# Will this change to a Trainium2 kernel pass its check?

The kernel runs 3 model parts in a row (whispe, codegen350, persimmon) on the 8 cores of one Trainium2 chip. It is written with Tile and Bass and kept as a source tree under src/, which a build step joins into one file. The check builds it, runs it in the instruction-level simulator with the race detector on, and compares the outputs with a reference. The source before the change passes.

## The change

~~~diff
--- a/src/codegen350/loads.py
+++ b/src/codegen350/loads.py
@@ -1,5 +1,5 @@
 from src.common.stream import by_chunk, chunked, gated
-BEHIND = {8: "r_mix0", 10: "r_mix1"}
+BEHIND = {8: ("sent_m", 1), 11: ("sent_m", 2)}
 def loads(K):
     m, w = K.mem, lambda n: K.ins["codegen350_" + n]
     wu, wd = by_chunk(w("w_up")), w("w_down").rearrange("(k p) n -> p k n", p=128)
--- a/src/codegen350/order.py
+++ b/src/codegen350/order.py
@@ -15,14 +15,16 @@
     heads(K, 0)
     K.pool.wait_ge(*quadnorm.arrived(K, 4))
     before.deal(K, 2)
-    fuse.chunk(K, 2)
+    for k in (2, 3):
+        fuse.chunk(K, k)
     heads(K, 1)
     before_out.send(K, 0)
     before_out.send(K, 1)
-    fuse.upper(K, 3)
+    for k in (4, 5):
+        fuse.upper(K, k)
     ffn.up(K, 1, 0)
     ffn.gelu(K, 1, 0)
-    for k in (4, 5):
+    for k in (6, 7):
         fuse.upper(K, k)
     K.pe.wait_ge(S.rr, 4)
     K.pe.wait_ge(S.ev, 6)
@@ -34,7 +36,7 @@
     K.act.preload_act_table_set("exp_and_others")
     K.pe.wait_ge(S.ve, 2)
     scores.maxima_row(K, HEADS, 3, 1, on_dve=True)
-    for k in (3, 4, 5):
+    for k in (4, 5, 6, 7):
         fuse.lower(K, k)
     ffn.hidden(K, 1, 0, 0)
     qkv.wait_heads(K)
@@ -60,14 +62,12 @@
     scores.maxima_row(K, HEADS, 4, 0, on_dve=True)
     softmax.piece(K, HEADS, 4, 0, 0)
     softmax.piece(K, HEADS, 4, 0, 1)
-    fuse.chunk(K, 6)
     before_out.add(K, 2)
     K.pool.wait_ge(S.r_p[3][1], exchange.HERE)
     before_out.send(K, 2)
     softmax.values(K, HEADS, 4, 0, 0)
     softmax.values(K, HEADS, 4, 0, 1)
     ffn.mixed(K, 0)
-    fuse.chunk(K, 7)
     ffn.hidden(K, 0, 0, 0)
     ffn.hidden(K, 0, 0, 1)
     out.add(K, 1)
--- a/src/common/exchange.py
+++ b/src/common/exchange.py
@@ -11,9 +11,9 @@
 def _send(K, dst, src, arrival, sent, **pattern):
     K.pool.remote_dma_broadcast_einops(dst, src, remote_sem=arrival, local_sem=sent, **pattern)
 def gather(K, dst, src, arrival):
-    _send(K, dst, src, arrival, K.sem.sent, repeat="R p f -> S p R f")
+    _send(K, dst, src, arrival, K.sem.sent_h, repeat="R p f -> S p R f")
 def deal_tokens(K, dst, src, arrival):
-    _send(K, dst, src, arrival, K.sem.sent, rearrange="R (S p) T c -> S (T p) R c")
+    _send(K, dst, src, arrival, K.sem.sent_m, rearrange="R (S p) T c -> S (T p) R c")
 def deal_rows(K, dst, src, arrival, sent):
     _send(K, dst, src, arrival, sent, rearrange="R (S p) T f -> S (R p) T f")
 def place_rows(K, dst, src, arrival):
--- a/src/common/sems.py
+++ b/src/common/sems.py
@@ -11,7 +11,7 @@
     rq sw t2 r1 rr vt vtt ve
     sq fa fu bc br be bs bu
     f3 y3
-    sent sent_p0 sent_p1 sent_y got0 got0b got1 got20 got21 got22 got23 fin
+    sent sent_m sent_h sent_p0 sent_p1 sent_y got0 got0b got1 got20 got21 got22 got23 fin
 """.split()
 REMOTE = """
     hello
--- a/src/common/stream.py
+++ b/src/common/stream.py
@@ -1,4 +1,4 @@
-from src.common.exchange import HERE
+from src.common.exchange import SENT
 from src.common.sems import RING
 def stream(K, first, loads, depth=RING):
     ring = K.sem.ring
@@ -11,8 +11,8 @@
             K.sp.wait_ge(ring[(k - depth) % RING], 16 * ((k - depth) // RING + 1))
         K.sp.dma_start(out=dst, in_=src).then_inc(ring[k % RING], 16)
 def gated(K, loads, behind):
-    for at, name in behind.items():
-        loads[at] = (*loads[at], (getattr(K.sem, name), HERE))
+    for at, (name, sends) in behind.items():
+        loads[at] = (*loads[at], (getattr(K.sem, name), SENT * sends))
     return loads
 def landed(K, k):
     return K.sem.ring[k % RING], 16 * (k // RING + 1)
--- a/src/persimmon/config.py
+++ b/src/persimmon/config.py
@@ -3,10 +3,9 @@
 NAME = "persimmon_"
 CHUNKS, TILES, PIECES = 8, 8, 4
 DOWN = (2, 3, 4, 5, 6, 7, 0, 1)
-WD = [(k, n) for n in range(4) for k in (2, 4, 6, 0)]
 BLOCK = 5
 TILE0 = 20
-LOADS = [*(f"wu{c + 8 * f}" for c in range(8) for f in range(2)), *(f"wd{k}{n}" for k, n in WD), "bd"]
+LOADS = [*(f"wu{c + 8 * f}" for c in range(8) for f in range(2)), *(f"wd{k}{n}" for k in DOWN for n in range(2)), "bd"]
 def load(name):
     return len(FIRST) + len(SECOND) + LOADS.index(name)
 
--- a/src/persimmon/ffn.py
+++ b/src/persimmon/ffn.py
@@ -25,14 +25,12 @@
         K.dve.wait_ge(S.dn, 20)
     split = r.rearrange("q (s T p) -> q s T p", T=2, s=8)
     K.dve.tensor_tensor(out=halves_first(hid(K)[:, m, :]), in0=split, in1=split, op=ALU.mult).then_inc(S.sq, 1)
-def wait_weights(K, n, T, half):
-    if T == 0:
-        for k in DOWN[4 * half : 4 * half + 4 : 2]:
-            K.pe.wait_ge(*landed(K, load(f"wd{k}{n}")))
 def down_first(K, n, T):
     if (n, T) == (0, 0):
         K.pe.wait_ge(K.sem.sq, 6)
-    wait_weights(K, n, T, 0)
+        for k in DOWN[:4]:
+            for half in range(2):
+                K.pe.wait_ge(*landed(K, load(f"wd{k}{half}")))
     ffn.down(K, BLOCK, n, T, terms(K)[:4], stop=False)
 def terms(K):
     return [(hid(K)[:, k, :], K.mem.wd3[:, k, :]) for k in DOWN]
@@ -40,7 +38,9 @@
     S, mem = K.sem, K.mem
     if (n, T) == (0, 0):
         K.pe.wait_ge(S.sq, 8)
-    wait_weights(K, n, T, 1)
+        for k in DOWN[4:]:
+            for half in range(2):
+                K.pe.wait_ge(*landed(K, load(f"wd{k}{half}")))
     ffn.down(K, BLOCK, n, T, terms(K)[4:], start=False)
     part = mem.part[:].rearrange("p T a c -> p T (a c)")
     sent = [(S.sent_p0, 96), (S.sent_p1, 64)] if n == 0 else []
--- a/src/persimmon/loads.py
+++ b/src/persimmon/loads.py
@@ -1,15 +1,18 @@
-from src.common.kit import quarter, row
+from src.common.kit import row
 from src.common.stream import gated
-from src.persimmon.config import WD
-BEHIND = {1: "r_h0", 6: "r_h4", 19: "r_h5"}
+from src.persimmon.config import DOWN
+BEHIND = {2: ("sent_h", 1), 9: ("sent_p1", 2), 13: ("sent_h", 4), 17: ("sent_h", 5), 28: ("sent_h", 6)}
 def loads(K):
     S, m, w = K.sem, K.mem, lambda n: K.ins["persimmon_" + n]
     wu = w("w_up").rearrange("(f j p u) n -> p (f j) u n", f=2, j=4, u=2)
     wd = w("w_down").rearrange("(k p) n -> p k n", p=128)
-    gates = {0: [(S.fu, 8)], 2: [(S.q, 9), (S.tab, 1)], 4: [(S.q, 9)], 6: [(S.zp, 3)]}
+    gates = {0: [(S.fu, 8)], 1: [(S.fu, 8)], 2: [(S.q, 9), (S.tab, 1)], 3: [(S.q, 9)], 4: [(S.q, 9)], 5: [(S.q, 9)]}
     out = [
         *[(m.wu3[:, c], wu[:, c // 2, c % 2]) for low in range(8) for c in (low, low + 8)],
-        *[(m.wd3[:, k : k + 2, quarter(n, 512)], wd[:, k : k + 2, quarter(n, 512)], *gates[k]) for k, n in WD],
+        *[
+            (m.wd3[:, k, cols], wd[:, k, cols], *gates.get(k, [(S.zp, 3)]))
+            for k in DOWN for cols in (slice(0, 1024), slice(1024, 2048))
+        ],
         (m.bd3[:], row(w("b_down")), (S.dn, 12)),
     ]
     return gated(K, out, BEHIND)
--- a/src/schedule.py
+++ b/src/schedule.py
@@ -28,7 +28,9 @@
     landed_rows(K, K.sp, (0, 1), K.sem.got0)
 def finish(K):
     S = K.sem
-    K.pool.wait_ge(S.sent, 15 * SENT)
+    K.pool.wait_ge(S.sent, 6 * SENT)
+    K.pool.wait_ge(S.sent_m, 3 * SENT)
+    K.pool.wait_ge(S.sent_h, 6 * SENT)
     K.pool.wait_ge(S.sent_y, 9 * 8)
     K.pool.wait_ge(S.sent_p0, 6 * SENT)
     K.pool.wait_ge(S.sent_p1, 4 * SENT)
~~~

## Review

The diff splits the semaphore sent into sent, sent_m and sent_h, and makes stream gates wait on the sender's own count instead of arrivals. This search, from the names in the exchange.py and stream.py hunks, asks: who increments and who waits on each of these semaphores, where are SENT and HERE set, and who still uses sent?

~~~text
$ grep -rnE '\bsent\b|sent_[mhp]|\bgather\(|deal_tokens\(|deal_rows\(|place_rows\(|SENT|\bHERE =|BEHIND|gated\(' src
src/schedule.py:5:from src.common.exchange import SENT
src/schedule.py:31:    K.pool.wait_ge(S.sent, 15 * SENT)
src/schedule.py:33:    K.pool.wait_ge(S.sent_p0, 6 * SENT)
src/schedule.py:34:    K.pool.wait_ge(S.sent_p1, 4 * SENT)
src/common/stream.py:13:def gated(K, loads, behind):
src/common/fold.py:22:    place_rows(K, dst, K.mem.y[:, f, :], K.sem.r_y[f])
src/common/quadnorm.py:44:    gather(K, m.every[:, slot], m.hT[:, q, :], S.r_h[q])
src/common/ffn.py:29:def keep(K, i, n, T, dst, sent=()):
src/common/ffn.py:32:    for gate in sent:
src/common/ffn.py:36:def deal(K, i, n, dst, src, arrival, sent):
src/common/ffn.py:40:    deal_rows(K, dst, src, arrival, sent)
src/common/exchange.py:4:HERE, PLACED, SENT = 16, 64, 16
src/common/exchange.py:6:    K.pool.remote_sem_update_broadcast(K.sem.hello, K.sem.sent, bir_kernel_barrier=CORES)
src/common/exchange.py:10:    K.pool.remote_sem_update_broadcast(sem, K.sem.sent)
src/common/exchange.py:11:def _send(K, dst, src, arrival, sent, **pattern):
src/common/exchange.py:12:    K.pool.remote_dma_broadcast_einops(dst, src, remote_sem=arrival, local_sem=sent, **pattern)
src/common/exchange.py:13:def gather(K, dst, src, arrival):
src/common/exchange.py:14:    _send(K, dst, src, arrival, K.sem.sent, repeat="R p f -> S p R f")
src/common/exchange.py:15:def deal_tokens(K, dst, src, arrival):
src/common/exchange.py:16:    _send(K, dst, src, arrival, K.sem.sent, rearrange="R (S p) T c -> S (T p) R c")
src/common/exchange.py:17:def deal_rows(K, dst, src, arrival, sent):
src/common/exchange.py:18:    _send(K, dst, src, arrival, sent, rearrange="R (S p) T f -> S (R p) T f")
src/common/exchange.py:19:def place_rows(K, dst, src, arrival):
src/common/sems.py:14:    sent sent_p0 sent_p1 sent_y got0 got0b got1 got20 got21 got22 got23 fin
src/whispe/ffn.py:34:    sent = [(S.sent_p0, 32)] if b == 2 and n == 0 else []
src/whispe/ffn.py:35:    ffn.keep(K, b, n, T, mem.part[:, b % 2, T, 512 * n : 512 * n + 512], sent)
src/whispe/ffn.py:38:    ffn.deal(K, b, n, mem.pe[:, b, :, half], mem.part[:, b % 2, :, half], S.r_p[b][n], (S.sent_p0, S.sent_p1)[b % 2])
src/whispe/oproj.py:11:    deal_tokens(K, m.mixg[:, b], m.mix[:, b], S.r_mix[b])
src/persimmon/ffn.py:46:    sent = [(S.sent_p0, 96), (S.sent_p1, 64)] if n == 0 else []
src/persimmon/ffn.py:48:    ffn.keep(K, BLOCK, n, T, part[:, T, cols], sent)
src/persimmon/ffn.py:54:        deal_rows(K, landing(K, n), part[:, :, cols], S.r_l[n], S.sent)
src/persimmon/loads.py:4:BEHIND = {1: "r_h0", 6: "r_h4", 19: "r_h5"}
src/persimmon/loads.py:15:    return gated(K, out, BEHIND)
src/persimmon/out.py:32:    place_rows(K, K.y2[n][:, :], K.mem.y3[:, n, :], K.sem.r_z[n])
src/codegen350/ffn.py:49:    sent = [((S.sent_p0, 64), (S.sent_p1, 32))[b]] if n == 0 else []
src/codegen350/ffn.py:50:    ffn.keep(K, i, n, T, mem.part[:, b, T, 512 * n : 512 * n + 512], sent)
src/codegen350/ffn.py:53:    ffn.deal(K, i, n, mem.pe[:, b, :, half], mem.part[:, b, :, half], S.r_p[i][n], (S.sent_p0, S.sent_p1)[b])
src/codegen350/loads.py:2:BEHIND = {8: "r_mix0", 10: "r_mix1"}
src/codegen350/loads.py:12:    return gated(K, out, BEHIND)
~~~

The search shows gather called at quadnorm.py:44, deal_tokens at whispe/oproj.py:11, and final waits on sent, sent_p0 and sent_p1 at schedule.py:31, 33 and 34. From that hit at quadnorm.py:44, this read asks: what must be ordered before each gather?

~~~text
$ cat -n src/common/quadnorm.py | sed -n '1,60p'
1	from src.common.exchange import HERE, gather
2	from src.common.kit import ALU, BF, EPS
3	def chain_bank(K, q):
4	    return K.mem.bank(7 if q in (0, 2) else 6)
5	def read(K, q, src):
6	    S, st, mv = K.sem, K.mem.stat[:, q, :], K.mem.mv[:, q, :]
7	    K.settle(K.dve.bn_stats(out=st, in_=src))
8	    K.settle(K.dve.bn_aggr(out=mv, in_=st))
9	    K.dve.scalar_tensor_tensor(out=mv[:, 1:2], in0=mv[:, 0:1], scalar=mv[:, 0:1], in1=mv[:, 1:2], op0=ALU.mult, op1=ALU.add).then_inc(S.cmb, 1)
10	def combine(K, q):
11	    S, m = K.sem, K.mem
12	    K.pe.wait_ge(S.cmb, q + 1)
13	    K.pe.matmul(chain_bank(K, q)[:, 256:258], lhsT=m.quad[:].rearrange("k j t -> k (j t)"), rhs=m.mv[:, q, :], start=True, stop=True).then_inc(S.cmo, 1)
14	def finish(K, q, src, gain=None, bias=None, tables=None):
15	    S, m = K.sem, K.mem
16	    mom = chain_bank(K, q)[:, 256:258]
17	    cent, out, var, rstd = m.cent[:, q % 2, :], m.hq[:, q % 2, :], m.var[:, q : q + 1], m.rstd[:, q : q + 1]
18	    K.dve.wait_ge(S.cmo, q + 1)
19	    K.settle(K.dve.tensor_scalar(out=var, in0=mom[:, 0:1], scalar1=mom[:, 0:1], scalar2=mom[:, 1:2], op0=ALU.mult, op1=ALU.subtract))
20	    K.dve.tensor_scalar(out=var, in0=var, scalar1=-1.0, scalar2=EPS, op0=ALU.mult, op1=ALU.add).then_inc(S.vr, 1)
21	    K.pool.wait_ge(S.vr, q + 1)
22	    K.pool.tensor_tensor(out=rstd, in0=var, in1=m.half[:], op=ALU.pow).then_inc(S.pw, 1)
23	    if gain is not None:
24	        if tables:
25	            K.dve.wait_ge(*tables)
26	        K.settle(K.dve.scalar_tensor_tensor(out=cent, in0=src, scalar=mom[:, 0:1], in1=gain, op0=ALU.subtract, op1=ALU.mult))
27	    K.dve.wait_ge(S.pw, q + 1)
28	    if q >= 2:
29	        K.dve.wait_ge(S.tq, q - 1)
30	    if gain is not None:
31	        K.dve.scalar_tensor_tensor(out=out, in0=cent, scalar=rstd, in1=bias, op0=ALU.mult, op1=ALU.add).then_inc(S.hq, 1)
32	    else:
33	        K.dve.tensor_scalar(out=out, in0=src, scalar1=mom[:, 0:1], scalar2=rstd, op0=ALU.subtract, op1=ALU.mult).then_inc(S.hq, 1)
34	def turn(K, q, slot):
35	    S, m = K.sem, K.mem
36	    out = chain_bank(K, q).bitcast(BF)[:, 640:896]
37	    K.pe.wait_ge(S.hq, q + 1)
38	    for u in range(2):
39	        t = K.pe.transpose(out[:, 128 * u : 128 * u + 128], m.hq[:, q % 2, u:256:2], m.ident[:])
40	    t.then_inc(S.tq, 1)
41	    K.act.wait_ge(S.tq, q + 1)
42	    K.act.copy(out=m.hT[:, q, :], in_=out).then_inc(S.hs, 1)
43	    K.pool.wait_ge(S.hs, q + 1)
44	    gather(K, m.every[:, slot], m.hT[:, q, :], S.r_h[q])
45	def gathered(K, slot, c):
46	    j, u = divmod(c, 2)
47	    at = 32 * (4 * u + j)
48	    return K.mem.every[:, slot, :, at : at + 32]
49	def arrived(K, q):
50	    return K.sem.r_h[q], HERE
~~~

The search shows final counts at schedule.py:31, 33 and 34; the diff replaces the one at line 31 (15 sends on sent) by 6 on sent, 3 on sent_m and 6 on sent_h. This read asks: in what order does schedule.py run the three blocks, in which order are the loads joined into one stream, and what does finish do after its waits?

~~~text
$ cat -n src/schedule.py | sed -n '1,70p'
1	from src.codegen350 import config as second
2	from src.codegen350 import loads as second_loads
3	from src.codegen350 import order as codegen350
4	from src.common import consts, quadnorm, stream, vectors
5	from src.common.exchange import SENT
6	from src.common.outputs import landed_rows, store
7	from src.persimmon import config as third
8	from src.persimmon import loads as third_loads
9	from src.persimmon import order as persimmon
10	from src.persimmon.out import landed_on
11	from src.whispe import config as first
12	from src.whispe import loads as first_loads
13	from src.whispe import order as whispe
14	def prelude(K):
15	    consts.first_vectors(K)
16	    consts.units(K)
17	    consts.masks(K)
18	def weights(K):
19	    stream.stream(K, 0, first_loads.first_loads(K))
20	    whispe_weights = first_loads.loads(K)
21	    stream.stream(K, first.load("wo0"), whispe_weights[:2])
22	    vectors.small_loads(K)
23	    stream.stream(K, first.load("wo2"), whispe_weights[2:])
24	    stream.stream(K, first.load("xq0"), first_loads.own_tokens(K))
25	    stream.stream(K, second.load("wq"), second_loads.loads(K))
26	    stream.stream(K, third.load("wu0"), third_loads.loads(K))
27	    K.sp.wait_ge(*quadnorm.arrived(K, 5))
28	    landed_rows(K, K.sp, (0, 1), K.sem.got0)
29	def finish(K):
30	    S = K.sem
31	    K.pool.wait_ge(S.sent, 15 * SENT)
32	    K.pool.wait_ge(S.sent_y, 9 * 8)
33	    K.pool.wait_ge(S.sent_p0, 6 * SENT)
34	    K.pool.wait_ge(S.sent_p1, 4 * SENT)
35	    landed_on(K, K.dve, 1)
36	    landed_on(K, K.dve, 2)
37	    landed_on(K, K.act, 3)
38	    K.pool.nop().then_inc(S.fin, 1)
39	    K.act.nop().then_inc(S.fin, 1)
40	def layers(K):
41	    S, m = K.sem, K.mem
42	    prelude(K)
43	    done = {(S.got0, 1): [K.y0[:, :]], (S.got0b, 1): [K.y0b[:, :]], (S.got1, 1): [K.y1[:, :]], **{(S.got2[n], 1): [K.y2[n][:, :]] for n in range(4)}, (S.fin, 2): [*(t[:] for t in m.placed), m.psum[:]]}
44	    with K.tc.tile_critical(name="layers", done=done):
45	        weights(K)
46	        whispe.heads(K)
47	        whispe.rounds(K)
48	        whispe.blocks(K)
49	        codegen350.layer(K)
50	        persimmon.layer(K)
51	        finish(K)
52	    store(K)
~~~

The stream calls at schedule.py:18-26 issue the weight loads on SP in order, so a gate holds later weights too; finish waits once per sent semaphore. quadnorm.py:41-44 has Pool issue gather q after hs, with no wait on an earlier send. From turn and oproj.py:11, this asks: which calls issue the six gathers and three deals, and which waits on Pool and on r_h and r_mix stand in src/whispe?

~~~text
$ grep -rnE 'turn\(|oproj\.|before\.|pool\.wait_ge|arrived\(|r_mix|r_h\b|landed_tokens|before_out\.|blocks\(K|def |deal_tokens' src/whispe
src/whispe/config.py:6:def load(name):
src/whispe/norm_in.py:4:def stats(K, i):
src/whispe/norm_in.py:13:    K.pool.wait_ge(S.st, i + 1)
src/whispe/norm_in.py:15:def normalize(K, i):
src/whispe/norm_in.py:20:def turned(K, b):
src/whispe/norm_in.py:22:def turn(K, i):
src/whispe/norm_in.py:32:def gain(K, b):
src/whispe/norm_in.py:46:def wait_chunk(K, b, c):
src/whispe/order.py:7:def heads(K):
src/whispe/order.py:14:        norm_in.turn(K, i)
src/whispe/order.py:21:        norm_in.turn(K, i)
src/whispe/order.py:28:        norm_in.turn(K, i)
src/whispe/order.py:47:def stats(K, b):
src/whispe/order.py:50:def keep(K, b):
src/whispe/order.py:53:def rounds(K):
src/whispe/order.py:55:    def piece(n):
src/whispe/order.py:57:    def values(n):
src/whispe/order.py:59:    def unit(r, T, h):
src/whispe/order.py:61:    def row(r, bank=None):
src/whispe/order.py:63:    def mix(b):
src/whispe/order.py:66:        oproj.deal_mix(K, b)
src/whispe/order.py:67:    def norm():
src/whispe/order.py:69:        oproj.finish(K, 0)
src/whispe/order.py:81:        (values, 9), (piece, 11), (oproj.turn, K, 0),
src/whispe/order.py:83:        (values, 11), (mix, 1), (oproj.project, K, 0),
src/whispe/order.py:93:def blocks(K):
src/whispe/order.py:95:    oproj.turn(K, 1)
src/whispe/order.py:97:    oproj.project(K, 1)
src/whispe/order.py:103:            oproj.finish(K, 1)
src/whispe/order.py:105:            quadnorm.turn(K, 1, 1)
src/whispe/order.py:106:            oproj.turn(K, 2)
src/whispe/order.py:108:            oproj.project(K, 2)
src/whispe/order.py:111:    oproj.finish(K, 2)
src/whispe/order.py:117:            quadnorm.turn(K, 2, 2)
src/whispe/order.py:133:            tables.turn(K)
src/whispe/order.py:135:            quadnorm.turn(K, 3, 0)
src/whispe/order.py:142:def pieces(K, b):
src/whispe/order.py:145:def deal(K, b):
src/whispe/ffn.py:5:def up(K, b, m):
src/whispe/ffn.py:7:        K.pe.wait_ge(*quadnorm.arrived(K, b))
(66 lines in all)
~~~

The result shows gathers 1, 2 and 3 at whispe/order.py:105, 117 and 135, a Pool wait at norm_in.py:13 and a PE wait on an arrival at whispe/ffn.py:7; r_mix waits are not in these lines. From those lines, this read asks: in what Pool order do the mix deals, the gathers and the feed-forward deals of whispe stand, and what precedes each?

~~~text
$ cat -n src/whispe/order.py | sed -n '50,129p'
50	def keep(K, b):
51	    for x in range(3):
52	        qkv.keep(K, b, x)
53	def rounds(K):
54	    S = K.sem
55	    def piece(n):
56	        softmax.piece(K, HEADS, n // 6, n // 6, n % 6)
57	    def values(n):
58	        softmax.values(K, HEADS, n // 6, n // 6, n % 6)
59	    def unit(r, T, h):
60	        scores.score_unit(K, HEADS, r, r, T, h)
61	    def row(r, bank=None):
62	        scores.maxima_row(K, HEADS, r, r, bank=bank)
63	    def mix(b):
64	        if b == 0:
65	            exchange.wait_hello(K)
66	        oproj.deal_mix(K, b)
67	    def norm():
68	        quadnorm.combine(K, 0)
69	        oproj.finish(K, 0)
70	    steps = [
71	        (piece, 0), (piece, 1),
72	        (values, 0), (piece, 2), (unit, 1, 1, 0),
73	        (values, 1), (piece, 3), (unit, 1, 1, 1),
74	        (values, 2), (piece, 4), (unit, 2, 0, 0),
75	        (values, 3), (piece, 5), (K.pe.wait_ge, S.colv, 2), (row, 1, 7),
76	        (values, 4), (values, 5), (mix, 0),
77	        (piece, 6), (piece, 7), (unit, 2, 0, 1),
78	        (piece, 8), (unit, 2, 1, 0), (values, 6),
79	        (values, 7), (piece, 9), (unit, 2, 1, 1),
80	        (values, 8), (piece, 10),
81	        (values, 9), (piece, 11), (oproj.turn, K, 0),
82	        (values, 10), (row, 2), (vectors.quad_tables, K),
83	        (values, 11), (mix, 1), (oproj.project, K, 0),
84	        (piece, 12), (piece, 13),
85	        (piece, 14), (norm,), (values, 12),
86	        (values, 13), (piece, 15),
87	        (values, 14), (piece, 16),
88	        (values, 15), (piece, 17), (quadnorm.turn, K, 0, 0),
89	        (values, 16), (values, 17), (mix, 2),
90	    ]
91	    for step, *what in steps:
92	        step(*what)
93	def blocks(K):
94	    K.pe.wait_ge(K.sem.tq4, 2)
95	    oproj.turn(K, 1)
96	    consts.warm(K, 5, 0)
97	    oproj.project(K, 1)
98	    consts.warm(K, 10, 0)
99	    for m in range(4):
100	        ffn.up(K, 0, m)
101	        if m == 0:
102	            quadnorm.combine(K, 1)
103	            oproj.finish(K, 1)
104	        if m == 2:
105	            quadnorm.turn(K, 1, 1)
106	            oproj.turn(K, 2)
107	        if m == 3:
108	            oproj.project(K, 2)
109	    ffn.down_first(K, 0)
110	    quadnorm.combine(K, 2)
111	    oproj.finish(K, 2)
112	    pieces(K, 0)
113	    deal(K, 0)
114	    for m in range(4):
115	        ffn.up(K, 1, m)
116	        if m == 0:
117	            quadnorm.turn(K, 2, 2)
118	        if m % 2:
119	            fuse.chunk(K, m // 2)
120	    tables.widen(K)
121	    ffn.down_first(K, 1)
122	    pieces(K, 1)
123	    deal(K, 1)
124	    out.add(K, 0)
125	    next_norm.read(K, 0)
126	    for m in range(4):
127	        ffn.up(K, 2, m)
128	        if m == 0:
129	            quadnorm.combine(K, 3)
~~~

order.py:76, 83 and 89 issue the three mix deals, and 88, 105, 117 the first three gathers; those lines show no wait on a send between them, and oproj.turn at 81 stands before deal 1. From local_sem in the exchange.py hunk, this search asks: what do the docs say raises local_sem, when relative to the remote one, and in which order do two sends finish?

~~~text
$ grep -rnE 'local_sem|remote_dma_broadcast_einops' docs
(library or docs, not printed)
~~~

The docs lines did not show when local_sem rises, and 04-gpsimd-engine.md:367 and 01-bass.md:366 point to a docstring and to collectives.md; 05-dma-engines.md:181 also names local_sem. The hazard is that 16 or 32 on sent_m may be met by mixed sends. From these pointers, this asks: which library lines state the rule on local_sem and on send completion order?

~~~text
$ grep -rnE 'local_sem.{0,80}(order|wait|race|after|before|count|incr|rais|16)|(order|race|after|finish|complet|land).{0,80}local_sem|sends? .{0,60}(in order|any order|out of order|same queue)' lib/concourse
(library or docs, not printed)
~~~

The search did not show a completion order; it pointed to bass_interp.py line 1549, which mentions a full count of local_sem, and to tile.py lines 632 to 752. From that pointer, this read asks: how does the simulator group the sends that share one local_sem, and does a partial count retire the earlier send?

~~~text
$ cat -n lib/concourse/bass_interp.py | sed -n '1525,1600p'
(library or docs, not printed)
~~~

bass_interp.py lines 1548 to 1550 concern an access that no semaphore of the receiving core announces: it is retired once the sender's local_sem has the whole count of its group. Those lines did not show grouping or a partial count. The open question remains for sent_m at 16 and 32 and for sent_h at 16, 64 and 80. From local_sem at 05-dma-engines.md:181, this asks: what do the docs say a wait below a pending total means to the race detector?

~~~text
$ grep -rnE 'semaphore race|race detector.{0,200}(semaphore|increment|send)|(different|concurrent|several|other|unordered) increments|(sends?|DMAs?|transfers?) .{0,60}(finish|complete|land)s? (in|out of) (any |issue |program )?order|partial count|SemaphoreRace' docs
(library or docs, not printed)
~~~

The docs lines did not show how a wait below a pending total is judged. From the race-detector state named in bass_interp.py, this asks: which library lines state how the detector treats increments unordered with a semaphore wait, and sends of one queue?

~~~text
$ grep -rnE '(class|raise|error|Error)\W?.{0,20}Semaphore\w*Race|[Ss]emaphore race|races? on semaphore|(unordered|concurrent|different|other|later|racing) (semaphore )?(increments?|updates?|sends?)|(increments?|sends?).{0,50}(unordered|not ordered|out of order|in order|may overtake|FIFO|any subset)' lib/concourse
(library or docs, not printed)
~~~

The search pointed to a SemaphoreRace class at race_detector.pyi line 42 and to tile.py line 654, on a later send that finishes early. From that line, this read asks: what must a wait on a local_sem count name?

~~~text
$ cat -n lib/concourse/tile.py | sed -n '630,662p'
(library or docs, not printed)
~~~

tile.py lines 632 to 633 say that a collective's slot named as local_sem counts finished DMAs on the sending core. Lines 653 to 654 bar further sends on such a slot once a wait_inc on it stands that Pool does not execute, because one completing early could fill the count. The first search shows no wait on sent before schedule.py:31. From its hit at oproj.py:11, this asks: what does Pool wait for before each mix deal, and where is r_mix read?

~~~text
$ cat -n src/whispe/oproj.py | sed -n '1,50p'
1	from src.common import quadnorm
2	from src.common.softmax import mix
3	from src.common.exchange import HERE, deal_tokens
4	from src.common.kit import ALU, BF, quarter, rows_of
5	from src.common.stream import landed
6	from src.whispe.config import HEADS, load
7	def deal_mix(K, b):
8	    S, m = K.sem, K.mem
9	    mix(K, HEADS, b, b)
10	    K.pool.wait_ge(S.mix, b + 1)
11	    deal_tokens(K, m.mixg[:, b], m.mix[:, b], S.r_mix[b])
12	def turn(K, b):
13	    S, m = K.sem, K.mem
14	    out = quadnorm.chain_bank(K, b).bitcast(BF)[:, 640:896]
15	    if b == 0:
16	        K.pe.wait_ge(S.mq, 2)
17	    elif b == 1:
18	        K.pe.wait_ge(S.mix, 3)
19	    else:
20	        K.pe.wait_ge(S.hs, 1)
21	    K.pe.wait_ge(S.r_mix[b], HERE)
22	    for s in range(8):
23	        ins = K.pe.transpose(out[:, 32 * s : 32 * s + 32], m.mixg[:, b, s, :], m.ident[0:32, 0:32])
24	    ins.then_inc(S.mt, 1)
25	    K.dve.wait_ge(S.mt, b + 1)
26	    K.dve.tensor_copy(out=m.mixgT[:, b % 2], in_=out.rearrange("p (s t) -> p s t", s=8)).then_inc(S.mg, 1)
27	def project(K, b):
28	    S, m, out = K.sem, K.mem, quadnorm.chain_bank(K, b)[:, 0:256]
29	    if b == 0:
30	        for j in range(4):
31	            K.dve.wait_ge(*landed(K, load(f"xq{j}")))
32	    K.pe.wait_ge(S.mg, b + 1)
33	    for j in range(4):
34	        K.pe.matmul(out[rows_of(j)], lhsT=m.ones[0:1, 0:32], rhs=m.bo1[0:1, quarter(j)], start=True, stop=False)
35	    for s in range(8):
36	        if b == 0 and s % 2 == 0:
37	            K.pe.wait_ge(*landed(K, load(f"wo{s // 2}")))
38	        for j in range(4):
39	            ins = K.pe.matmul(out[rows_of(j)], lhsT=m.mixgT[:, b % 2, s, :], rhs=m.wo1[:, s, quarter(j)], start=False, stop=s == 7)
40	    ins.then_inc(S.zp, 1)
41	    K.dve.wait_ge(S.zp, b + 1)
42	    K.dve.tensor_tensor(out=m.z[:, b, :], in0=out, in1=m.xq[:, b, :], op=ALU.add).then_inc(S.zc, 1)
43	    K.dve.wait_ge(S.zc, b + 1)
44	    quadnorm.read(K, b, m.z[:, b, :])
45	def finish(K, b):
46	    m = K.mem
47	    quadnorm.finish(K, b, m.z[:, b, :], m.tableq[:, 0, :], m.tableq[:, 1, :], tables=(K.sem.tq4, 2))
~~~

oproj.py:10-11 answers: Pool waits for S.mix at b + 1 before each deal, with no wait on an earlier send, and r_mix is read on PE at line 21. The SP gates at sent_m 16 and 32 can therefore count a later deal; fuse ordering, SBUF placement and the persimmon gates on weights stay unread. Does the check report that race or something else first?

## Verdict

1. Change: SP weight gates wait on sender counts instead of arrivals. codegen350 loads 8 and 11 wait sent_m 16 and 32; persimmon loads wait sent_h 16, 64, 80, 96 and sent_p1 32. The fuse chunks move, and the down weights load as halves.
2. Before: each gate named its own r_mix[b] or r_h[q]; the diff shows the names. The wait on sent in src/ stood at schedule.py:31, for the total.
3. sent_m now: order.py:76, 83, 89 issue three deals. oproj.py:10-11 makes Pool wait for S.mix b + 1, not for a completed send. PE's r_mix[0] wait (oproj.py:21) is an arrival on another semaphore. tile.py:653-654 bars further sends on a collective's slot after a wait_inc there that Pool does not execute, since one completing early could fill the count; SP's wait_ge here likely has the same weakness. So deal 1 or 2 can meet 16, and deal 2 can meet 32. This likely fires.
4. sent_h: quadnorm.py:43-44 waits only for hs before gather. The same fault is likely at 16, 64, 80; 96 equals the finish total of six sends.
5. sent_p1 at 32: codegen350/ffn.py:49 lists 32 as a gate before reuse, likely ordering the later sends; keep was not opened.
6. Open: fuse order and banks, SBUF under the wd halves, SP blocking behind earlier gates. These were not read and could fail differently.
7. The sent_m count weighs most: semaphore race.

Forecast: semaphore race.

## The check

~~~text
tile_stack_whispe_codegen350_persimmon.py: 40 modules, 1508 lines
E   concourse.bass_interp.WorkerRaceCondition: Worker process crashed during simulation: 1 (exit code 1), 2 (exit code 1), 3 (exit code 1), 4 (exit code 1), 5 (exit code 1), 6 (exit code 1), 7 (exit code 1), 8 (exit code 1)
E   Worker 1 raised bass_rust.SemaphoreRace: Pool (I-1045) increments semaphore 173 from 16 to 32 and is not ordered after SP (I-282)'s wait for it >= 16, which can be met by Pool (I-927) (incremented it to 16) and also by this update: on hardware the wait may pass after either.
E   (The other workers' errors are in this exception's `raised`, and on stderr.)
1 failed
~~~

## Finding the cause

The message names semaphore 173, raised from 16 to 32 by Pool while an SP wait at 16 is unordered with it. From the sems.py hunk in the diff, this read asks: how are the names turned into numbers?

~~~text
$ cat -n src/common/sems.py | sed -n '1,50p'
1	RING = 8
2	LOCAL = """
3	    st pw1 nrm tr hev hevv
4	    q qe aug
5	    sc sc0 mx mp mr mq s2 ex av rs mix
6	    mt mg zp zc
7	    dv cmb cmo vr pw hq tq hs
8	    up ge dn ea ev
9	    fo yq
10	    small col colv tab tp4 tq4
11	    rq sw t2 r1 rr vt vtt ve
12	    sq fa fu bc br be bs bu
13	    f3 y3
14	    sent sent_m sent_h sent_p0 sent_p1 sent_y got0 got0b got1 got20 got21 got22 got23 fin
15	""".split()
16	REMOTE = """
17	    hello
18	    r_mix0 r_mix1 r_mix2
19	    r_h0 r_h1 r_h2 r_h3 r_h4 r_h5
20	    r_p00 r_p01 r_p10 r_p11 r_p20 r_p21 r_p30 r_p31 r_p40 r_p41
21	    r_l0 r_l1 r_l2 r_l3
22	    r_c0
23	    r_y0 r_y1 r_y2 r_y3 r_y4
24	    r_z0 r_z1 r_z2 r_z3
25	""".split()
26	class Sems:
27	    def __init__(self, tc):
28	        self.ring = [tc.alloc_semaphore(f"ring{i}") for i in range(RING)]
29	        for name in LOCAL:
30	            setattr(self, name, tc.alloc_semaphore(name))
31	        for name in REMOTE:
32	            setattr(self, name, tc.alloc_semaphore(name, fresh=True))
33	        self.got2 = [getattr(self, f"got2{n}") for n in range(4)]
34	        self.r_mix = [getattr(self, f"r_mix{b}") for b in range(3)]
35	        self.r_h = [getattr(self, f"r_h{q}") for q in range(6)]
36	        self.r_p = [[getattr(self, f"r_p{f}{n}") for n in range(2)] for f in range(5)]
37	        self.r_l = [getattr(self, f"r_l{n}") for n in range(4)]
38	        self.r_c = [self.r_c0]
39	        self.r_y = [getattr(self, f"r_y{f}") for f in range(5)]
40	        self.r_z = [getattr(self, f"r_z{n}") for n in range(4)]
~~~

sems.py allocates ring, then LOCAL, then REMOTE in order, but does not show the numbers. From the names I-282, I-927 and I-1045 in the message, this asks: does check.log name the source lines or the semaphore behind them, and does it print other SemaphoreRace messages?

~~~text
$ grep -rnE 'SemaphoreRace|I-282|I-927|I-1045|\.py:[0-9]+|RaceCondition' check.log
29:bass_rust.SemaphoreRace: Pool (I-1045) increments semaphore 173 from 16 to 32 and is not ordered after SP (I-282)'s wait for it >= 16, which can be met by Pool (I-927) (incremented it to 16) and also by this update: on hardware the wait may pass after either.
43:bass_rust.SemaphoreRace: Pool (I-1045) increments semaphore 173 from 16 to 32 and is not ordered after SP (I-282)'s wait for it >= 16, which can be met by Pool (I-927) (incremented it to 16) and also by this update: on hardware the wait may pass after either.
57:bass_rust.SemaphoreRace: Pool (I-1045) increments semaphore 173 from 16 to 32 and is not ordered after SP (I-282)'s wait for it >= 16, which can be met by Pool (I-927) (incremented it to 16) and also by this update: on hardware the wait may pass after either.
71:bass_rust.SemaphoreRace: Pool (I-1045) increments semaphore 173 from 16 to 32 and is not ordered after SP (I-282)'s wait for it >= 16, which can be met by Pool (I-927) (incremented it to 16) and also by this update: on hardware the wait may pass after either.
85:bass_rust.SemaphoreRace: Pool (I-1045) increments semaphore 173 from 16 to 32 and is not ordered after SP (I-282)'s wait for it >= 16, which can be met by Pool (I-927) (incremented it to 16) and also by this update: on hardware the wait may pass after either.
99:bass_rust.SemaphoreRace: Pool (I-1045) increments semaphore 173 from 16 to 32 and is not ordered after SP (I-282)'s wait for it >= 16, which can be met by Pool (I-927) (incremented it to 16) and also by this update: on hardware the wait may pass after either.
113:bass_rust.SemaphoreRace: Pool (I-1045) increments semaphore 173 from 16 to 32 and is not ordered after SP (I-282)'s wait for it >= 16, which can be met by Pool (I-927) (incremented it to 16) and also by this update: on hardware the wait may pass after either.
127:bass_rust.SemaphoreRace: Pool (I-1045) increments semaphore 173 from 16 to 32 and is not ordered after SP (I-282)'s wait for it >= 16, which can be met by Pool (I-927) (incremented it to 16) and also by this update: on hardware the wait may pass after either.
141:E   concourse.bass_interp.WorkerRaceCondition: Worker process crashed during simulation: 1 (exit code 1), 2 (exit code 1), 3 (exit code 1), 4 (exit code 1), 5 (exit code 1), 6 (exit code 1), 7 (exit code 1), 8 (exit code 1)
142:E   Worker 1 raised bass_rust.SemaphoreRace: Pool (I-1045) increments semaphore 173 from 16 to 32 and is not ordered after SP (I-282)'s wait for it >= 16, which can be met by Pool (I-927) (incremented it to 16) and also by this update: on hardware the wait may pass after either.
145:INFO     concourse:_compat.py:1108   [tile-sched] seeded slot tags at schedule_block entry: 0
146:INFO     concourse:_compat.py:1108 coresim phase load the stock activation tables: 0.45s wall, 0.45s cpu in this process
[cut]
~~~

The printed lines of check.log repeat the same message, I-927 and I-1045 on Pool against I-282 on SP, and give no kernel source line or semaphore name for it. The earlier library search pointed to race_detector.pyi line 42. From that pointer, this read asks: does the detector's stub say that an increment ordered after the threshold was met is accepted, which decides between per-send semaphores and Pool waits?

~~~text
$ cat -n lib/concourse/race_detector.pyi | sed -n '1,80p'
(library or docs, not printed)
~~~

The lines read in the stub do not show whether an ordered later increment is accepted. Besides sent_m and sent_h, the SP gate on sent_p1 at 32 stands below its total of 4 sends (schedule.py:34). From keep and deal in common/ffn.py, found by the first search, this read asks: is a later sent_p1 send ordered behind a wait for 32?

~~~text
$ cat -n src/common/ffn.py | sed -n '22,50p'
22	    for k, (l, r) in enumerate(terms):
23	        ins = K.pe.matmul(
24	            bank_of(K, d), lhsT=l[:, 128 * T : 128 * T + 128], rhs=r[:, 512 * n : 512 * n + 512],
25	            start=start and k == 0, stop=stop and k == len(terms) - 1,
26	        )
27	    if stop:
28	        ins.then_inc(S.dn, 1)
29	def keep(K, i, n, T, dst, sent=()):
30	    S, d = K.sem, 4 * i + 2 * n + T
31	    eng = (K.act, K.dve)[T]
32	    for gate in sent:
33	        eng.wait_ge(*gate)
34	    eng.wait_ge(S.dn, d + 1)
35	    (K.act.copy if T == 0 else K.dve.tensor_copy)(out=dst, in_=bank_of(K, d)).then_inc((S.ea, S.ev)[T], 1)
36	def deal(K, i, n, dst, src, arrival, sent):
37	    S, e = K.sem, 2 * i + n
38	    K.pool.wait_ge(S.ea, e + 1)
39	    K.pool.wait_ge(S.ev, e + 1)
40	    deal_rows(K, dst, src, arrival, sent)
~~~

common/ffn.py lines 32-40 answer yes for codegen350 as listed: keep waits for the gate, raises ea or ev, and Pool's deal waits on both. So sent_p1 is left as it is, while sent_m and sent_h get a slot per gated group. From alloc_semaphore in sems.py, this asks: how many semaphores does a core have, so that five more fit?

~~~text
$ grep -rnE '[0-9]+ (hardware )?semaphores|semaphores? (limit|budget|ids?|indices|range)|out of semaphores' docs
(library or docs, not printed)
~~~

SKILL.md line 55 and 00-overview.md line 102 answer that a core has 256 semaphores, of which some are reserved; the reported number is 173, and the patch adds five. The cure gives each SP gate on mix deals and gathers a slot whose full total it awaits. Does the check then pass, or does another part of the change fail?

Pool I-1045 raises semaphore 173 from 16 to 32 without order after SP I-282's wait for 16, which I-927 also meets. The printed lines of the log do not name 173; it is likely sent_m or sent_h, which both have a gate at 16. The changed exchange.py puts three mix deals on sent_m and six gathers on sent_h. Pool issues them behind S.mix (whispe/oproj.py:10-11) and S.hs (quadnorm.py:43-44), neither of which waits for an earlier send's completion. The changed BEHIND tables make SP wait below those totals: 16 and 32 on sent_m; 16, 64 and 80 on sent_h. A later send can make up such a count. The old gates named one arrival semaphore each.

~~~diff
--- a/src/codegen350/loads.py
+++ b/src/codegen350/loads.py
@@ -1,5 +1,5 @@
 from src.common.stream import by_chunk, chunked, gated
-BEHIND = {8: ("sent_m", 1), 11: ("sent_m", 2)}
+BEHIND = {8: ("sent_m0", 1), 11: ("sent_m1", 1)}
 def loads(K):
     m, w = K.mem, lambda n: K.ins["codegen350_" + n]
     wu, wd = by_chunk(w("w_up")), w("w_down").rearrange("(k p) n -> p k n", p=128)
--- a/src/common/exchange.py
+++ b/src/common/exchange.py
@@ -10,10 +10,10 @@
     K.pool.remote_sem_update_broadcast(sem, K.sem.sent)
 def _send(K, dst, src, arrival, sent, **pattern):
     K.pool.remote_dma_broadcast_einops(dst, src, remote_sem=arrival, local_sem=sent, **pattern)
-def gather(K, dst, src, arrival):
-    _send(K, dst, src, arrival, K.sem.sent_h, repeat="R p f -> S p R f")
-def deal_tokens(K, dst, src, arrival):
-    _send(K, dst, src, arrival, K.sem.sent_m, rearrange="R (S p) T c -> S (T p) R c")
+def gather(K, dst, src, arrival, sent):
+    _send(K, dst, src, arrival, sent, repeat="R p f -> S p R f")
+def deal_tokens(K, dst, src, arrival, sent):
+    _send(K, dst, src, arrival, sent, rearrange="R (S p) T c -> S (T p) R c")
 def deal_rows(K, dst, src, arrival, sent):
     _send(K, dst, src, arrival, sent, rearrange="R (S p) T f -> S (R p) T f")
 def place_rows(K, dst, src, arrival):
--- a/src/common/quadnorm.py
+++ b/src/common/quadnorm.py
@@ -41,7 +41,7 @@
     K.act.wait_ge(S.tq, q + 1)
     K.act.copy(out=m.hT[:, q, :], in_=out).then_inc(S.hs, 1)
     K.pool.wait_ge(S.hs, q + 1)
-    gather(K, m.every[:, slot], m.hT[:, q, :], S.r_h[q])
+    gather(K, m.every[:, slot], m.hT[:, q, :], S.r_h[q], S.sent_h[q])
 def gathered(K, slot, c):
     j, u = divmod(c, 2)
     at = 32 * (4 * u + j)
--- a/src/common/sems.py
+++ b/src/common/sems.py
@@ -11,7 +11,7 @@
     rq sw t2 r1 rr vt vtt ve
     sq fa fu bc br be bs bu
     f3 y3
-    sent sent_m sent_h sent_p0 sent_p1 sent_y got0 got0b got1 got20 got21 got22 got23 fin
+    sent sent_m0 sent_m1 sent_m2 sent_h0 sent_h1 sent_h2 sent_h3 sent_p0 sent_p1 sent_y got0 got0b got1 got20 got21 got22 got23 fin
 """.split()
 REMOTE = """
     hello
@@ -31,6 +31,8 @@
         for name in REMOTE:
             setattr(self, name, tc.alloc_semaphore(name, fresh=True))
         self.got2 = [getattr(self, f"got2{n}") for n in range(4)]
+        self.sent_m = [getattr(self, f"sent_m{b}") for b in range(3)]
+        self.sent_h = [getattr(self, f"sent_h{g}") for g in (0, 1, 1, 1, 2, 3)]
         self.r_mix = [getattr(self, f"r_mix{b}") for b in range(3)]
         self.r_h = [getattr(self, f"r_h{q}") for q in range(6)]
         self.r_p = [[getattr(self, f"r_p{f}{n}") for n in range(2)] for f in range(5)]
--- a/src/persimmon/loads.py
+++ b/src/persimmon/loads.py
@@ -1,7 +1,7 @@
 from src.common.kit import row
 from src.common.stream import gated
 from src.persimmon.config import DOWN
-BEHIND = {2: ("sent_h", 1), 9: ("sent_p1", 2), 13: ("sent_h", 4), 17: ("sent_h", 5), 28: ("sent_h", 6)}
+BEHIND = {2: ("sent_h0", 1), 9: ("sent_p1", 2), 13: ("sent_h1", 3), 17: ("sent_h2", 1), 28: ("sent_h3", 1)}
 def loads(K):
     S, m, w = K.sem, K.mem, lambda n: K.ins["persimmon_" + n]
     wu = w("w_up").rearrange("(f j p u) n -> p (f j) u n", f=2, j=4, u=2)
--- a/src/schedule.py
+++ b/src/schedule.py
@@ -29,8 +29,10 @@
 def finish(K):
     S = K.sem
     K.pool.wait_ge(S.sent, 6 * SENT)
-    K.pool.wait_ge(S.sent_m, 3 * SENT)
-    K.pool.wait_ge(S.sent_h, 6 * SENT)
+    for sent in S.sent_m:
+        K.pool.wait_ge(sent, SENT)
+    for sent, sends in zip((S.sent_h0, S.sent_h1, S.sent_h2, S.sent_h3), (1, 3, 1, 1)):
+        K.pool.wait_ge(sent, sends * SENT)
     K.pool.wait_ge(S.sent_y, 9 * 8)
     K.pool.wait_ge(S.sent_p0, 6 * SENT)
     K.pool.wait_ge(S.sent_p1, 4 * SENT)
--- a/src/whispe/oproj.py
+++ b/src/whispe/oproj.py
@@ -8,7 +8,7 @@
     S, m = K.sem, K.mem
     mix(K, HEADS, b, b)
     K.pool.wait_ge(S.mix, b + 1)
-    deal_tokens(K, m.mixg[:, b], m.mix[:, b], S.r_mix[b])
+    deal_tokens(K, m.mixg[:, b], m.mix[:, b], S.r_mix[b], S.sent_m[b])
 def turn(K, b):
     S, m = K.sem, K.mem
     out = quadnorm.chain_bank(K, b).bitcast(BF)[:, 640:896]
~~~

The semaphore race at 16 likely disappears, because each SP gate on a mix deal or gather then waits for the full total of its own slot. The sent_p1 gate is likely accepted through the wait in keep. The outputs likely match; the moved fuse chunks and the down-weight halves remain unread and could still fail.

~~~text
tile_stack_whispe_codegen350_persimmon.py: 40 modules, 1512 lines
Relative error of output 0 in the simulator: 3.332e-03
Relative error of output 1 in the simulator: 4.742e-03
Relative error of output 2 in the simulator: 5.692e-03
1 passed
~~~

The fix was run again with one part left out at a time (lines of the changed kernel):
- src/codegen350/loads.py:2: needed; without it: E   TypeError: 'list' object is not an instance of 'SemaphoreHandle'
- src/common/exchange.py:13: needed; without it: E   TypeError: common_exchange__deal_tokens() takes 4 positional arguments but 5 were given
- src/common/quadnorm.py:44: needed; without it: E   TypeError: common_exchange__gather() missing 1 required positional argument: 'sent'
- src/common/sems.py:14: needed; without it: E   AttributeError: 'common_sems__Sems' object has no attribute 'sent_m0'. Did you mean: 'sent_m'?
- src/common/sems.py:34: needed; without it: E   AttributeError: 'common_sems__Sems' object has no attribute 'sent_m'. Did you mean: 'sent_m0'?
- src/persimmon/loads.py:4: needed; without it: E   TypeError: 'list' object is not an instance of 'SemaphoreHandle'
- src/schedule.py:32: needed; without it: E   TypeError: 'list' object is not an instance of 'SemaphoreHandle'
- src/whispe/oproj.py:11: needed; without it: E   TypeError: common_exchange__deal_tokens() missing 1 required positional argument: 'sent'

## Why

The changed exchange.py put three mix deals on sent_m and six gathers on sent_h, and BEHIND made SP wait for part of those totals. Pool issues a deal after S.mix (oproj.py:10-11) and a gather after S.hs (quadnorm.py:43-44); neither line waits for an earlier send's completion. The check raised SemaphoreRace: Pool I-1045 takes semaphore 173 from 16 to 32, not ordered after SP I-282's wait for 16, which I-927 or I-1045 could meet. With both semaphores split so that each of these gates awaits its slot's full total, the kernel passed. The runs do not isolate which of the two was 173.

In these runs, an SP gate failed where a later send, unordered after the wait, could also meet its count; the gates on mix deals and gathers held where no send outside the awaited count raised their semaphore.

Read before the verdict: src/common/quadnorm.py:1-60, src/schedule.py:1-70, src/whispe/order.py:50-129, lib/concourse/bass_interp.py:1525-1600, lib/concourse/tile.py:630-662, src/whispe/oproj.py:1-50.
